# Will this change to a Trainium2 kernel pass its check?

The kernel runs 3 model parts in a row (t5enc, olmod, granited) on the 8 cores of one Trainium2 chip. It is written with Tile and Bass and kept as a source tree under src/, which a build step joins into one file. The check builds it, runs it in the instruction-level simulator with the race detector on, and compares the outputs with a reference. The source before the change passes.

## The change

~~~diff
--- a/src/granited/plan.py
+++ b/src/granited/plan.py
@@ -2,9 +2,9 @@
 from src.common.spans import A, B, C, D, E, F, G, H, I, J, K, L, M, N, O, Q, S
 from src.granited.config import BATCH, KT_PITCH
 PLACES = {
-    "kc": places(8192, K.at, I.at),
-    "wq": places(8192, K.at + 8192, D.at),
-    "wo": places(8192, K.at + 16384, B.at + 8192),
+    "kc": places(8192, D.at, I.at),
+    "wq": places(8192, K.at + 16384, K.at),
+    "wo": places(8192, K.at + 8192, B.at + 8192),
     "wk": place(G.at, 2048),
     "wv": place(G.at + 2048, 2048),
     "vc": place(G.at + 4096, 8192),
@@ -13,6 +13,7 @@
     "gains": place(H.end - 192, 192),
     "gain_g_a": place(H.end - 1216, 1024),
     "own_half": place(H.end - 1280, 64),
+    "angles_wide": place(H.end - 1792, 512),
     "wgu": places(16384, L.at, F.at, A.at, A.at + 16384),
     "wd": places(8192, F.at + 16384, M.at, C.at, C.at + 8192),
 }
@@ -23,7 +24,6 @@
     {
         "kt": 2 * BATCH * KT_PITCH, "rot_q0": 256, "rot_q1": 256, "rot_k": 256, "mask": 64, "ones_d": 256, "eps": 32, "angles": 128,
         "keep": 256, "swap": 256, "cos_sin": 32, "rot_full": 256, "rep_m": 256, "xt_in": 1024, "x_own": 512,
-        "angles_wide": 512,
     },
 )
 PLACES |= pack(
--- a/src/olmod/config.py
+++ b/src/olmod/config.py
@@ -19,7 +19,7 @@
 NT = 4
 NR = NG // NT
 NEG = -(2.0**100)
-WARM_A, WARM_B, WARM_Z, WARM_X = 6, 16, 6, 3
+WARM_A, WARM_B, WARM_Z, WARM_X = 2, 4, 6, 3
 def input_shard_spec():
     cols, own, cache = (None, EVERY), (EVERY,), (None, EVERY, None, None)
     return {
--- a/src/olmod/inputs.py
+++ b/src/olmod/inputs.py
@@ -2,13 +2,13 @@
 from src.common.types import BF16, D, F32, P
 from src.olmod.config import B, DC, FL, HD, HL, NG, NJ, NL
 PIECE = 4 * KIB
-EARLY = 8
 def load_list(k):
-    k.kc, k.vc, k.wg, k.wu = [], [], [], []
+    k.kc, k.vc, k.wg, k.wu = [], [], [None] * DC, [None] * DC
     k.wd, k.wd_tiles = [[None] * 4 for _ in range(2)], [[], []]
     units = [("w", lambda: _projections(k))]
-    units += [(which, lambda which=which, g=g: _cache(k, which, g)) for which in "kv" for g in range(NG)]
-    units.insert(1 + NG + EARLY, ("out", lambda: _out(k)))
+    units += [("k", lambda g=g: _cache(k, "k", g)) for g in range(NG)]
+    units += [("out", lambda: _out(k))]
+    units += [("v", lambda g=g: _cache(k, "v", g)) for g in range(NG)]
     units += [("mlp", lambda n=n: _mlp(k, n)) for n in range(4)]
     units += [("down", lambda: _down(k)), ("down", lambda: _last_down(k))]
     return LoadList(k.stream, k.name, units, PIECE)
@@ -37,7 +37,7 @@
     loads = []
     for place, chunks in (("gate", k.wg), ("up", k.wu)):
         t = k.sb(place, [P, 4, FL], BF16, slot=n)
-        chunks += [t[:, c, :] for c in range(4)]
+        chunks[4 * n : 4 * n + 4] = [t[:, c, :] for c in range(4)]
         loads.append(Load(t, by_partition(k.ins[f"w_{place}"], DC)[:, 4 * n : 4 * n + 4, :]))
     return loads
 def _down_rows(k):
--- a/src/olmod/plan.py
+++ b/src/olmod/plan.py
@@ -1,29 +1,33 @@
 from src.common.arena import pack, place, places
-from src.common.spans import A, B, C, D, E, F, G, H, I, J, K, L, M, N, O, Q, S
+from src.common.spans import A, B, C, D, E, F, H, I, J, K, L, M, N, O, Q, S
 from src.olmod.config import NG
 PAGE = 4096
 def _pages(span):
     return [span.at + PAGE * g for g in range(span.size // PAGE)]
-_KEYS = _pages(L) + _pages(D) + _pages(F)
-_VALUES = _pages(G)[:1] + _pages(B) + _pages(G)[1:] + _pages(K)[:4]
-assert len(_KEYS) == len(_VALUES) == NG
+_KEYS = _pages(L) + _pages(K) + _pages(D)
+assert len(_KEYS) == NG
 PLACES = {
-    "wqkv": place(K.at, 8192, 3),
+    "wqkv": places(8192, I.at, N.at, M.at),
     "k": places(PAGE, *_KEYS),
-    "v": places(PAGE, *_VALUES),
-    "kt": place(A.at, PAGE, 6),
+    "v": places(PAGE, *_KEYS),
+    "kt": place(F.at, PAGE, 6),
     "wo": place(I.at, 8192),
     "z_mine": place(I.at + PAGE, PAGE),
-    "gate": places(8192, _KEYS[0], _KEYS[4], _KEYS[8], K.at + 16384),
-    "up": places(8192, _KEYS[2], _KEYS[6], _KEYS[10], M.at),
+    "gate": places(8192, F.at, F.at + 16384, L.at, K.at),
+    "up": places(8192, F.at + 8192, M.at, L.at + 8192, K.at + 8192),
     "down": place(A.at, 8192, 3),
-    "down_f": place(_VALUES[1], PAGE),
-    "down_q": place(_VALUES[2], 2048, 2),
-    "x1n": place(_VALUES[3], PAGE),
-    "res": place(_VALUES[4], 2048),
-    "sg": place(_VALUES[5], PAGE),
+    "down_f": place(B.at, PAGE),
+    "down_q": place(B.at + PAGE, 2048, 2),
+    "x1n": place(B.at + 2 * PAGE, PAGE),
+    "res": place(B.at + 3 * PAGE, 2048),
+    "sg": place(B.at + 4 * PAGE, PAGE),
     "xn": place(J.at, PAGE),
     "gains": place(S.end - 1024, 1024),
+    "e": place(N.at, 4352),
+    "et": place(N.at + 4352, 3264),
+    "x1t": place(N.at, 1536),
+    "mt_all": place(N.at + 1536, 1536),
+    "junk": place(N.at + 3072, 256, 2),
 }
 PLACES |= pack(
     [C.whole], {"ss_all": 384, "a_all": 4096, "b_all": 4160, "z_all": 4096, "d_all": 2080, "a_mine": 512, "b_mine": 544, "ss_m": 32}
@@ -36,12 +40,11 @@
     },
 )
 PLACES |= pack(
-    [O.whole, N.whole, E.whole, (S.at, S.end - 1024)],
+    [(O.at, O.at + 3072), (S.at, S.end - 1024), (E.at + 3072, E.end)],
     {
         "xt": 1536, "sq": 384, "ss_mine": 384, "qkg": 768, "vn": 512, "ss_row": 32, "ss_junk": 384, "scales": 32, "mx": 32, "m": 32,
-        "nb": 32, "sums": 32, "den": 32, "diag_den": 384, "rden": 384, "mixt": 192, "e": 4352, "et": 3264, "mt_all": 1536,
-        "x1t": 1536, "d_mine": 544, "ss_a": 32, "r_a": 32, "diag": 96, "ss_parts": 32, "hid": (1024, 2), "hidt": (384, 2),
-        "junk": (256, 2),
+        "nb": 32, "sums": 32, "den": 32, "diag_den": 384, "rden": 384, "mixt": 192, "d_mine": 544, "ss_a": 32, "r_a": 32, "diag": 96,
+        "ss_parts": 32, "hid": (1024, 2), "hidt": (384, 2),
     },
 )
 BANKS = {
--- a/src/olmod/stages.py
+++ b/src/olmod/stages.py
@@ -32,40 +32,46 @@
 def project(k):
     transpose_x(k)
     project_qk(k)
+    k.loads.take()
     k.exchange.stack_row(k.ss_all, k.ss_mine)
-def attend(k):
+def attend(k, idle):
     build_rotation(k)
     rotate_qk(k)
     kt = {}
     for g in range(NG):
         kt[g] = keys_transpose(k, g)
+        k.loads.take()
         if g == 2:
             open_scores(k)
         if g == NT - 1:
             project_v(k)
-        if g % NT == NT - 1:
-            k.loads.take()
         if g % NT == 0 and g:
             scores(k, g // NT - 1, kt)
     row_scales(k)
     scores(k, NR - 1, kt)
     k.loads.take(2)
     softmax(k)
+    idle()
     transpose_weights(k)
     for g in range(NG):
         weighted_values(k, g)
         if g == 3:
             denominators(k)
-    k.loads.take()
+        if g in (NT - 1, 2 * NT - 1):
+            k.loads.take()
     mix_to_rows(k)
     k.exchange.gather_rows(k.a_all, k.a_mine, B)
-def feed_forward(k):
+def feed_forward(k, idle, behind_loads):
     ex = k.exchange
     build_gains(k)
+    idle()
     warm_pe(k, WARM_A, k.zeros, ring="tp")
     output_projection(k)
     ex.gather_rows(k.b_all, k.b_mine, B)
     residual_on_pe(k)
+    idle()
+    k.loads.take(2)
+    behind_loads()
     warm_pe(k, WARM_B, k.zeros, ring="tp")
     warm_pe(k, WARM_X, k.zeros, k.b_all[:].bitcast(BF16)[:, 0, :8], ring="tp")
     first_residual(k)
--- a/src/schedule.py
+++ b/src/schedule.py
@@ -26,14 +26,12 @@
     t5enc.start(enc)
     t5enc.open_attention(enc)
     t5enc.attend(enc)
-    t5enc.feed_forward(enc)
-    encoder_to_olmo(enc, olmo)
+    t5enc.feed_forward(enc, lambda: olmo.loads.take(behind=enc.last_mm))
+    idle = encoder_to_olmo(enc, olmo)
     olmod.project(olmo)
-    olmo.loads.until("mlp")
-    olmod.attend(olmo)
+    olmod.attend(olmo, idle)
     granited.prepare(gran)
-    gran.loads.take(START)
-    olmod.feed_forward(olmo)
+    olmod.feed_forward(olmo, idle, lambda: gran.loads.take(START))
     olmo_to_granite(olmo, gran)
     gran.loads.beside = t5enc_output.store_outputs(enc, enc.nc.sync)
     granited.run(gran, olmo.res)
@@ -42,21 +40,23 @@
 def encoder_to_olmo(enc, olmo):
     olmod.alloc_landing(olmo)
     t5enc_output.open_outputs(enc, olmo.landing)
-    for n in range(len(DOWN_PARTS)):
+    olmo.loads.until("out")
+    parts = iter(range(len(DOWN_PARTS)))
+    def part():
+        n = next(parts)
         t5enc_output.down_part(enc, n)
         if n == 0:
             columns_to_rows(enc.exchange, olmo.xn, enc.yown[0])
-            olmo.loads.take(7, behind=enc.down_done[n])
         t5enc_output.send_output(enc, n)
-        if n == 1:
-            olmod_inputs.load_rows(olmo)
-            olmod_consts.build_constants(olmo)
-        if n == 2:
-            olmo.loads.take(7)
-            olmod_consts.build_attention_constants(olmo)
+    part()
+    part()
+    olmod_inputs.load_rows(olmo)
+    olmod_consts.build_constants(olmo)
+    part()
+    olmod_consts.build_attention_constants(olmo)
     enc.nc.scalar.preload_act_table_set("natural_log_exp_and_others")
     olmod.alloc_sends(olmo)
-    olmo.loads.take(8)
+    return part
 def olmo_to_granite(olmo, gran):
     packed = olmod.finish(olmo, lambda: granited.while_scattered(gran), lambda: granited.while_gathered(gran))
     gran.loads.take(GATHERED, behind=packed)
--- a/src/t5enc/plan.py
+++ b/src/t5enc/plan.py
@@ -57,6 +57,6 @@
     "ss": (6, 4),
     "tot": (7,),
     "ffn": (0, 1, 2, 3),
-    "down": tuple(range(7)),
+    "down": (4, 5, 6, 5, 3, 3),
 }
 
--- a/src/t5enc/stages.py
+++ b/src/t5enc/stages.py
@@ -98,7 +98,7 @@
     ffn_matmuls(k, 0, 1, "u", second[1], (0,))
     rstd_chain(k, 0)
     k.exchange.close()
-def feed_forward(k):
+def feed_forward(k, beside):
     k.hidall = [[k.sb("hidall", [P, CORES, HALF], BF16, slot=FT * half + j) for j in range(FT)] for half in range(2)]
     k.x1all[1] = k.sb("x1all", [P, 2, CORES, HALF], BF16, slot=1)
     k.exchange.open([*k.hidall[0][:2], k.x1all[1], k.ssall[1]], sends=5)
@@ -126,6 +126,7 @@
     ffn_matmuls(k, 1, 0, "g", last[0])
     rstd_chain(k, 1)
     ffn_matmuls(k, 1, 0, "u", last[1])
+    beside()
     rstd_spread(k, 1)
     ffn_hidden(k, 1, 0, *last)
     for j in range(1, FT):
~~~

## Review

The diff moves many places in src/olmod/plan.py and src/granited/plan.py by span letters such as K, D, F and N, and the diff does not show their sizes. Which offsets and sizes do the spans have?

~~~text
$ grep -rnE . src/common/spans.py
1:from dataclasses import dataclass
2:@dataclass(frozen=True)
3:class Span:
4:    at: int
5:    size: int
6:    @property
7:    def end(self):
8:        return self.at + self.size
9:    @property
10:    def whole(self):
11:        return self.at, self.end
12:_NEXT = [0]
13:def _span(size):
14:    at = _NEXT[0]
15:    _NEXT[0] += size
16:    return Span(at, size)
17:A = _span(24576)
18:B = _span(20480)
19:C = _span(16384)
20:D = _span(8192)
21:E = _span(4096)
22:F = _span(24576)
23:G = _span(12288)
24:H = _span(3072)
25:I = _span(8192)
26:J = _span(6144)
27:K = _span(24576)
28:L = _span(16384)
29:M = _span(12288)
30:N = _span(8192)
31:O = _span(6144)
32:Q = _span(10752)
33:S = _span(5984)
34:SHARED = _span(512)
35:SBUF_BYTES = 212832
36:assert _NEXT[0] == SBUF_BYTES, _NEXT
~~~

The spans have fixed sizes: K and F 24576, L 16384, D, I and N 8192, M 12288, H 3072. Twelve pages of 4096 fill L, K and D; how place and pack work was not in this file. The granite hunk moves angles_wide into H at H.end - 1792: who else lies in H there, and where does the second pack put its tiles?

~~~text
$ cat -n src/granited/plan.py | sed -n '1,75p'
1	from src.common.arena import pack, place, places
2	from src.common.spans import A, B, C, D, E, F, G, H, I, J, K, L, M, N, O, Q, S
3	from src.granited.config import BATCH, KT_PITCH
4	PLACES = {
5	    "kc": places(8192, K.at, I.at),
6	    "wq": places(8192, K.at + 8192, D.at),
7	    "wo": places(8192, K.at + 16384, B.at + 8192),
8	    "wk": place(G.at, 2048),
9	    "wv": place(G.at + 2048, 2048),
10	    "vc": place(G.at + 4096, 8192),
11	    "wkv": place(M.at + 8192, 4096),
12	    "gain_rows": place(M.at + 8192, 4096),
13	    "gains": place(H.end - 192, 192),
14	    "gain_g_a": place(H.end - 1216, 1024),
15	    "own_half": place(H.end - 1280, 64),
16	    "wgu": places(16384, L.at, F.at, A.at, A.at + 16384),
17	    "wd": places(8192, F.at + 16384, M.at, C.at, C.at + 8192),
18	}
19	assert A.end == B.at
20	PLACES |= pack([(N.at, O.end)], {"mg": (1024, 2), "xm": (1024, 2), "hg": (2048, 2), "xa": (1024, 2), "out": 4096})
21	PLACES |= pack(
22	    [Q.whole, (B.at + 16384, B.end)],
23	    {
24	        "kt": 2 * BATCH * KT_PITCH, "rot_q0": 256, "rot_q1": 256, "rot_k": 256, "mask": 64, "ones_d": 256, "eps": 32, "angles": 128,
25	        "keep": 256, "swap": 256, "cos_sin": 32, "rot_full": 256, "rep_m": 256, "xt_in": 1024, "x_own": 512,
26	        "angles_wide": 512,
27	    },
28	)
29	PLACES |= pack(
30	    [J.whole, S.whole, E.whole, (H.at, H.end - 1280)],
31	    {
32	        "ptx": 4352, "gain_g_m": 1024, "xr": (256, 2), "qx": 2112, "xg": 1024, "qkv": 192, "vrep": 256, "p": 512, "vxp": 256,
33	        "mixn": 128, "hz": 512, "th": 512, "zu": 512, "hid": 256, "last": 128, "mix_send": (256, 2), "x_send": (128, 2),
34	        "h_send": (256, 2), "fin": 512, "diag": (128, 2), "dsum": (32, 2), "hi": (64, 2), "lo": (64, 2), "root": (128, 2),
35	        "rstd": (128, 2), "bias": (32, 2), "sums": (32, 2), "pn": (32, 2), "tot": (32, 2), "rinv": (32, 2), "pr": (32, 2), "hr": (32, 2),
36	    },
37	)
38	BANKS = {
39	    "s": (0,),
40	    "kt": (2, 3),
41	    "first": (5, 6),
42	    "mm": (4, 5, 6),
43	    "small": (7,),
44	}
~~~

H also holds gains, gain_g_a and own_half, and the pack of lines 29 to 37 keeps the region H.at to H.end - 1280, so the new angles_wide bytes lie inside that region. Does pack fill the regions in order?

~~~text
$ grep -rnE . src/common/arena.py
1:import math
2:from dataclasses import dataclass
3:import concourse.bass as bass
4:from src.common.spans import SHARED
5:from src.common.types import P, size_of
6:BANK_BYTES = 2048
7:BANKS = 8
8:@dataclass(frozen=True)
9:class Place:
10:    slots: tuple
11:    size: int
12:def place(at, size, slots=1):
13:    return Place(tuple(at + i * size for i in range(slots)), size)
14:def places(size, *at):
15:    return Place(at, size)
16:def pack(spans, sizes):
17:    spans, out = [list(s) for s in spans], {}
18:    for name, size in sizes.items():
19:        size, slots = size if isinstance(size, tuple) else (size, 1)
20:        size = -(-size // 32) * 32
21:        span = next((s for s in spans if s[1] - s[0] >= size * slots), None)
22:        assert span, f"no room for {name} ({size} x {slots}): {spans}"
23:        out[name] = place(span[0], size, slots)
24:        span[0] += size * slots
25:    return out
26:class Arena:
27:    def __init__(self, tc, stack):
28:        self.sbuf = stack.enter_context(tc.tile_pool(name="arena", bufs=1))
29:        self.psum = stack.enter_context(tc.tile_pool(name="banks", bufs=1, space=bass.MemoryType.PSUM))
30:        self.made = 0
31:    def _label(self, name):
32:        self.made += 1
33:        return f"{name}_{self.made}"
34:    def sbuf_tile(self, name, shape, dtype, at):
35:        label = self._label(name)
36:        return self.sbuf.tile(shape, dtype, name=label, tag=label, offset=at)
37:    def psum_tile(self, name, shape, dtype, bank):
38:        label = self._label(name)
39:        return self.psum.tile(shape, dtype, name=label, tag=label, offset=bank * BANK_BYTES)
40:class Plan:
(60 lines in all)
~~~

Pack is first-fit: of the pack of lines 29 to 37 J takes 6144, S 5952, E 3520, so no granited tile of it reaches H, and angles_wide meets none of them. The src/olmod/plan.py hunk and its packs decide the neighbours from olmod: which olmod tiles lie in H and N?

~~~text
$ cat -n src/olmod/plan.py | sed -n '24,70p'
24	    "sg": place(_VALUES[5], PAGE),
25	    "xn": place(J.at, PAGE),
26	    "gains": place(S.end - 1024, 1024),
27	}
28	PLACES |= pack(
29	    [C.whole], {"ss_all": 384, "a_all": 4096, "b_all": 4160, "z_all": 4096, "d_all": 2080, "a_mine": 512, "b_mine": 544, "ss_m": 32}
30	)
31	PLACES |= pack(
32	    [(J.at + PAGE, J.end), Q.whole, H.whole],
33	    {
34	        "zeros": 1024, "ident_f": 512, "ones_f": 512, "row_b": 1536, "row_g": 1024, "kt_new": 3072, "v_new": 3072,
35	        "mask_b": 1280, "qm": 768, "rot": 512, "perm_f": 384, "perm": 192, "mask_a": 64, "eps": 32, "cols": 32,
36	    },
37	)
38	PLACES |= pack(
39	    [O.whole, N.whole, E.whole, (S.at, S.end - 1024)],
40	    {
41	        "xt": 1536, "sq": 384, "ss_mine": 384, "qkg": 768, "vn": 512, "ss_row": 32, "ss_junk": 384, "scales": 32, "mx": 32, "m": 32,
42	        "nb": 32, "sums": 32, "den": 32, "diag_den": 384, "rden": 384, "mixt": 192, "e": 4352, "et": 3264, "mt_all": 1536,
43	        "x1t": 1536, "d_mine": 544, "ss_a": 32, "r_a": 32, "diag": 96, "ss_parts": 32, "hid": (1024, 2), "hidt": (384, 2),
44	        "junk": (256, 2),
45	    },
46	)
47	BANKS = {
48	    "tp": (7, 5, 6),
49	    "b": (0, 1, 2, 3, 4),
50	}
~~~

The olmod packs are printed above as they stand before the change. The diff takes olmod loads at new points of src/olmod/stages.py and calls idle inside attend: where do the functions there allocate the tile junk?

~~~text
$ cat -n src/olmod/stages.py | sed -n '1,80p'
1	from src.common.exchange import halves
2	from src.common.matmul import warm_pe
3	from src.common.types import BF16, CORES, F32, P
4	from src.olmod.attention import (
5	    denominators, keys_transpose, mix_to_rows, open_scores, scores, softmax, transpose_weights, weighted_values,
6	)
7	from src.olmod.config import B, DC, FH, HC, NG, NL, NR, NT, WARM_A, WARM_B, WARM_X, WARM_Z
8	from src.olmod.consts import build_gains, build_rotation
9	from src.olmod.mlp import down, finish_down, gate_up, silu_product, sum_partials, transpose_hidden
10	from src.olmod.oproj import first_residual, first_residual_rows, output_projection, residual_on_pe
11	from src.olmod.output import second_residual
12	from src.olmod.qkv import project_qk, project_v, rotate_qk, row_scales, transpose_x
13	from src.olmod.rows import ROW, ROWS2
14	def alloc_landing(k):
15	    k.xn = k.sb("xn", [B, CORES, NL], BF16)
16	    k.x = k.xn[:].rearrange("b r n -> b (r n)")
17	    k.ss_all = k.sb("ss_all", [CORES, 2 * B], F32)
18	    k.a_all = k.sb("a_all", [B, CORES, NL], BF16)
19	    k.b_all = k.sb("b_all", [B, CORES, ROW], F32)
20	    k.z_all = k.sb("z_all", [B, CORES, NL], BF16)
21	    k.d_all = k.sb("d_all", [ROWS2, 4, ROW], F32)
22	    k.nc.gpsimd.memset(k.d_all[:], 0.0)
23	    k.ss_m = k.sb("ss_m", [ROWS2, 1], F32)
24	    k.nc.gpsimd.memset(k.ss_m[:], 1.0)
25	    k.landing = [k.xn, k.ss_all, k.a_all, k.b_all, k.z_all, k.d_all]
26	    k.v_dram = k.nc.dram_tensor("v_new_rows", [B, NL], BF16)
27	def alloc_sends(k):
28	    k.a_mine, k.b_mine = k.sb("a_mine", [B, NL], BF16), k.sb("b_mine", [B, ROW], F32)
29	    k.hid = [k.sb("hid", [B, HC], BF16) for _ in range(2)]
30	    k.hidt = [k.sb("hidt", [P, FH, B], BF16) for _ in range(2)]
31	    k.junk = [k.sb("junk", [B, P], BF16) for _ in range(2)]
32	def project(k):
33	    transpose_x(k)
34	    project_qk(k)
35	    k.exchange.stack_row(k.ss_all, k.ss_mine)
36	def attend(k):
37	    build_rotation(k)
38	    rotate_qk(k)
39	    kt = {}
40	    for g in range(NG):
41	        kt[g] = keys_transpose(k, g)
42	        if g == 2:
43	            open_scores(k)
44	        if g == NT - 1:
45	            project_v(k)
46	        if g % NT == NT - 1:
47	            k.loads.take()
48	        if g % NT == 0 and g:
49	            scores(k, g // NT - 1, kt)
50	    row_scales(k)
51	    scores(k, NR - 1, kt)
52	    k.loads.take(2)
53	    softmax(k)
54	    transpose_weights(k)
55	    for g in range(NG):
56	        weighted_values(k, g)
57	        if g == 3:
58	            denominators(k)
59	    k.loads.take()
60	    mix_to_rows(k)
61	    k.exchange.gather_rows(k.a_all, k.a_mine, B)
62	def feed_forward(k):
63	    ex = k.exchange
64	    build_gains(k)
65	    warm_pe(k, WARM_A, k.zeros, ring="tp")
66	    output_projection(k)
67	    ex.gather_rows(k.b_all, k.b_mine, B)
68	    residual_on_pe(k)
69	    warm_pe(k, WARM_B, k.zeros, ring="tp")
70	    warm_pe(k, WARM_X, k.zeros, k.b_all[:].bitcast(BF16)[:, 0, :8], ring="tp")
71	    first_residual(k)
72	    k.nc.scalar.preload_act_table_set("silu_and_others")
73	    gate_up(k, 0, range(DC))
74	    silu_product(k, 0)
75	    gate_up(k, 1, range(DC // 2))
76	    transpose_hidden(k, 0)
77	    gate_up(k, 1, range(DC // 2, DC))
78	    silu_product(k, 1)
79	    k.nc.scalar.preload_act_table_set("natural_log_exp_and_others")
80	    down(k, range(3))
~~~

The olmod H tiles rot to cols end at H.at + 1216, below angles_wide at H.at + 1280. alloc_sends makes junk at stages.py line 31, before attend, and the change puts junk at N.at + 3072, inside e and the second wqkv slot. Where are junk, e, et, x1t, mt_all, wqkv, alloc_sends and angles_wide made, used and released in src/?

~~~text
$ grep -rnE 'junk\b|\"(e|et|x1t|mt_all|wqkv|angles_wide)\"|k\.(e|et|x1t|mt_all|wqkv|w_?qkv|angles_wide)\b|alloc_sends|\.release\(|def sb\b' src
src/olmod/stages.py:27:def alloc_sends(k):
src/olmod/stages.py:31:    k.junk = [k.sb("junk", [B, P], BF16) for _ in range(2)]
src/olmod/inputs.py:16:    k.wqkv = [k.sb("wqkv", [P, DC, NL], BF16) for _ in range(3)]
src/olmod/inputs.py:17:    return [Load(t, by_partition(k.ins[name], DC)) for t, name in zip(k.wqkv, ("w_q", "w_k", "w_v"))]
src/olmod/mlp.py:13:    steps = [[(k.x1t[:, c, :], w[c][:, cols]) for w in (k.wg, k.wu)] for c in chunks]
src/olmod/mlp.py:52:        pipe.done("sum_packed", k.d_mine, k.gains, *k.junk, *tiles)
src/olmod/rows.py:15:    square = square_rows(k.nc, mine[:, NL // 2 + n : NL // 2 + n + 1], ps[n], k.junk[n][:], k.nc.scalar)
src/olmod/plan.py:11:    "wqkv": place(K.at, 8192, 3),
src/olmod/plan.py:41:        "xt": 1536, "sq": 384, "ss_mine": 384, "qkg": 768, "vn": 512, "ss_row": 32, "ss_junk": 384, "scales": 32, "mx": 32, "m": 32,
src/olmod/plan.py:42:        "nb": 32, "sums": 32, "den": 32, "diag_den": 384, "rden": 384, "mixt": 192, "e": 4352, "et": 3264, "mt_all": 1536,
src/olmod/plan.py:43:        "x1t": 1536, "d_mine": 544, "ss_a": 32, "r_a": 32, "diag": 96, "ss_parts": 32, "hid": (1024, 2), "hidt": (384, 2),
src/olmod/plan.py:44:        "junk": (256, 2),
src/olmod/attention.py:39:    k.e = k.sb("e", [P, NJ1 * P], BF16)
src/olmod/attention.py:43:        e = k.e[:, 512 * i : 512 * i + (P if new else 512)]
src/olmod/attention.py:46:    k.et = k.sb("et", [P, NJ1, PAIRS], BF16)
src/olmod/attention.py:50:        transposes(k.nc, ps, [k.e[:, P * j : P * (j + 1)] for j in range(j0, j1)], perm)
src/olmod/attention.py:51:        k.nc.vector.tensor_copy(k.et[:, j0:j1, :], ps[:])
src/olmod/attention.py:68:    accumulate(k.nc, k.ps_mix[:, cols], [(value(j), k.et[:, j, cols]) for j in range(NJ1)])
src/olmod/qkv.py:14:    wq, wk = k.wqkv[:2]
src/olmod/qkv.py:40:    wv = k.wqkv[2]
src/olmod/qkv.py:52:    ss, junk = k.sb("ss_row", [P, 2], F32), k.sb("ss_junk", [P, B, HL], F32)
src/olmod/qkv.py:57:        nc.vector.tensor_tensor_reduce(out=junk[:], in0=spread, in1=rows, **kw)
src/olmod/oproj.py:7:    mt = k.sb("mt_all", [P, DC, B], BF16)
src/olmod/oproj.py:33:    k.x1t = k.sb("x1t", [P, DC, B], BF16)
src/olmod/oproj.py:38:        copier(nc, half)[1](k.x1t[:, part.start : part.stop, :], k.ps_x1[half][:])
src/schedule.py:58:    olmod.alloc_sends(olmo)
src/common/arena.py:49:    def sb(self, arena, name, shape, dtype, slot=None, skip=0):
src/common/program.py:29:    def sb(self, name, shape, dtype, slot=None, skip=0):
src/common/norms.py:6:def square_rows(nc, total, rows, junk, engine, scale=1.0):
src/common/norms.py:9:        return nc.vector.tensor_tensor_reduce(out=junk, in0=rows, in1=rows, **kw)
src/common/norms.py:10:    return nc.scalar.activation(junk, rows, ACT.Square, scale=scale**0.5, accum_out=total)
src/granited/consts.py:33:    wide = k.sb("angles_wide", [1, 2, 4, 32], BF16)
src/granited/plan.py:26:        "angles_wide": 512,
src/t5enc/norm.py:10:    k.junk = k.sb("junk", [P, 3, DC], BF16)
src/t5enc/norm.py:13:    junk = k.junk2 if engine is k.nc.vector else k.junk
src/t5enc/norm.py:15:        square_rows(k.nc, k.ss[:, g, tt : tt + 1], k.xraw[:, a:b, tt, :], junk[:, 0 : b - a, :], engine, 1.0 / D)
src/t5enc/plan.py:29:    "junk": place(_MIX + 23552, 1536),
~~~

junk is made in alloc_sends (schedule.py line 58) and written at src/olmod/rows.py line 15, and e at N.at is made in attention.py line 39. What do the pages on Tile say of tiles with an explicit offset whose bytes overlap, and of a release or wait at allocation?

~~~text
$ grep -rnE 'overlap|offset=|releas' docs
(library or docs, not printed)
~~~

The grep pointed to docs/trainium-docs/programming-models/02-tile.md, lines 48 to 61: tiles with offsets may overlap, and a tile's first write waits for the last use of tiles written earlier on its bytes. What happens there when an older tile is touched after a newer one on its bytes, and does the rule count writes or allocations?

~~~text
$ cat -n docs/trainium-docs/programming-models/02-tile.md | sed -n '46,76p'
(library or docs, not printed)
~~~

Lines 48 to 64 of 02-tile.md settle it by writes: a tile's first write waits for the last use of tiles written earlier on its bytes, so an older tile whose later use depends on that write would close a cycle. junk, written late, is thus no hazard by its early allocation. Which encoder tiles, still used by the delayed down parts, lie where in src/t5enc/plan.py?

~~~text
$ cat -n src/t5enc/plan.py | sed -n '1,62p'
1	from src.common.arena import pack, place, places
2	from src.common.spans import A, B, C, D, E, F, G, H, I, J, K, M, N, O, Q, S
3	from src.t5enc.config import FT, HALF, T, TT, ZW
4	_QKV = C.at + 4096
5	_MIX = F.at
6	assert J.end == K.at == _MIX + 54272
7	PLACES = {
8	    "xraw": place(A.at, 24576),
9	    "mixall": place(A.at, 12288, 2),
10	    "xgT": place(B.at, 24576),
11	    "wd": place(B.at, 20480),
12	    "wk": place(_QKV, 4096, 2),
13	    "wq": place(_QKV + 8192, 4096, 2),
14	    "wv": place(_QKV + 16384, 8192),
15	    "x1all": places(12288, M.at, C.at),
16	    "gs": place(_QKV + 8192, 4 * HALF, 2),
17	    "us": place(_QKV + 11264, 4 * HALF, 2),
18	    "ge": place(_QKV + 14336, 4 * HALF, 2),
19	    "hid": place(_QKV + 17408, 2 * HALF, 4),
20	    "yown": place(E.at, 512, 8),
21	    "kT": place(_MIX, 3072),
22	    "qT": place(_MIX + 3072, 3072),
23	    "v": place(_MIX + 6144, 3072),
24	    "Z": place(_MIX + 9216, 2 * ZW, 4),
25	    "SB": place(_MIX + 20480, 4 * T, 3),
26	    "P": place(_MIX + 29696, 2 * T, 4),
27	    "PT": place(_MIX + 35840, 4 * TT * HALF, 2),
28	    "warm": place(_MIX + 20480, 1024),
29	    "junk": place(_MIX + 23552, 1536),
30	    "junk2": place(_MIX + 35840, 1536),
31	    "hidall": places(6144, *(F.at + 6144 * j for j in range(FT)), *(A.at + 6144 * j for j in range(FT - 1)), F.at + 6144 * FT),
32	    "Rh": place(H.at, 3072),
33	    "wg": place(K.at, 20480),
34	    "wu": place(K.at + 20480, 15360),
35	    "wu_late": place(K.at + 35840, 5120),
36	    "wo": place(N.at, 8192),
37	}
38	PLACES |= pack(
39	    [(O.at, S.end)],
40	    {
41	        "xsl": 3072, "x1res": 3072, "mix": 3072, "x1g": 3072, "R": 3072, "sq": (768, 2), "flip": 256, "gT": 64, "gT2": 32,
42	        "gv": 256, "gv2": 512, "ss": 96, "ms": 32, "rstd": 32, "rstdh": 32, "hi": (32, 2), "lo": (32, 2), "mhalf": 32,
43	        "total": 32, "ssown": 1536, "ssall0": 1536, "nmax": (32, 4), "rsum": (32, 4), "probe": 32, "newton": (32, 3),
44	    },
45	)
46	assert PLACES["sq"].slots[-1] + 768 == Q.end and D.end == E.at and G.end == H.at
47	PLACES["ssall"] = places(1536, *PLACES.pop("ssall0").slots, *PLACES["R"].slots)
48	BANKS = {
49	    "warm": (2,),
50	    "gains": (3, 4),
51	    "R": (4, 5),
52	    "kq0": (0, 1, 2, 3),
53	    "xT": (4, 5, 6, 7),
54	    "acc": (7, 6),
55	    "S": (0, 2),
56	    "PT": (4, 5),
57	    "ss": (6, 4),
58	    "tot": (7,),
59	    "ffn": (0, 1, 2, 3),
60	    "down": tuple(range(7)),
61	}
~~~

The plan shows enc.wd over all of B, hidall in F, G and A, yown over E, Rh over H and x1res at O.at + 3072. Whether the idle parts still need F (kt), A, B, E, H or O.at + 3072 is open, and so are banks 3 and 5. Which tiles do down_part and send_output, from the schedule hunk, read and write?

~~~text
$ grep -rnE . src/t5enc/output.py
1:from src.common.matmul import accumulate
2:from src.common.pipeline import Pipeline
3:from src.common.types import BF16, CORES, F32, P
4:from src.t5enc.config import DC, DOWN_PARTS, FT, OUTPUT_PIECES, T, TH
5:def alloc_outputs(k):
6:    k.yall = k.nc.dram_tensor("t5enc_rows", [T, CORES - 1, DC], BF16)
7:    k.yown, k.down_done = [], []
8:def open_outputs(k, landing):
9:    alloc_outputs(k)
10:    k.exchange.open([k.yall, *landing], sends=1 + len(landing), stream="out")
11:    k.exchange.ready(landing)
12:def down_part(k, n):
13:    nc = k.nc
14:    tt, q0, q1 = DOWN_PARTS[n]
15:    half, i = divmod(tt, TH)
16:    wd = k.wd[:].rearrange("p i (q m) -> p i m q", m=2)
17:    acc = k.ps("down", [P, 2, q1 - q0], F32, slot=n)
18:    own = k.sb("yown", [P, 2 * (q1 - q0)], BF16, slot=n)
19:    with Pipeline(k, f"down_{n}") as pipe:
20:        pipe.done("summed", *k.hidall[half], k.wd, k.x1res, k.const["ident"])
21:        pipe.done("stored", acc, own)
22:        hidden = [
23:            (k.hidall[half][j][:, r, i * P : (i + 1) * P], wd[:, r * FT + j, :, q0:q1]) for j in range(FT) for r in range(CORES)
24:        ]
25:        accumulate(nc, acc[:], hidden, stop=False)
26:        for m in range(2):
27:            residual = (k.x1res[:, m, tt * P : (tt + 1) * P], k.const["ident"][:, q0:q1])
28:            last = accumulate(nc, acc[:, m, :], [residual], start=False, stop=m == 1)
29:        pipe.signal(last, "summed")
30:        pipe.wait(nc.vector, "summed")
31:        pipe.signal(nc.vector.tensor_copy(own[:].rearrange("t (q m) -> t m q", m=2), acc[:]), "stored")
32:    k.yown.append(own)
33:    k.down_done.append(pipe.section)
34:def send_output(k, n):
35:    tt, q0, q1 = DOWN_PARTS[n]
36:    rows, cols = slice(tt * P, (tt + 1) * P), slice(2 * q0, 2 * q1)
37:    every = k.yall[:] if n == len(DOWN_PARTS) - 1 else None
38:    k.exchange.to_rank0(lambda rank: k.yall[rows, rank - 1, cols], k.yown[n][:], every)
39:    k.nc.scalar.dma_start(out=k.out[rows, cols], in_=k.yown[n][:])
40:def store_outputs(k, queue):
(46 lines in all)
~~~

down_part reads hidall, wd, x1res and the ident constant, and writes yown in E and a down bank; the grep did not show store_outputs past line 40. Diff and plan put granited.prepare before two of the delayed parts, and its pack puts hid, the send tiles and others in E on the same bytes as yown. Which tiles does prepare write in src/granited/stages.py?

~~~text
$ cat -n src/granited/stages.py | sed -n '10,62p'
10	from src.granited.oproj import gather_mix, project_out
11	from src.granited.residual import add_and_gather, finish, own_slice, transpose_input, transpose_own
12	def prepare(k):
13	    load_small(k)
14	    build_constants(k)
15	    build_patterns(k)
16	    zero_backgrounds(k, ("rot_q0", [P]), ("rot_q1", [P]), ("rot_k", [P]))
17	    build_rotations(k)
18	    transpose_gains(k)
19	    k.first_gain = gain_tile(k, "g_a", 0)
20	    k.own_half = k.sb("own_half", [64 + BATCH, BATCH], BF16)
21	    select_half(k.nc, k.own_half[:], k.const["ident"], k.program.index())
22	def while_scattered(k):
23	    k.first_wkv = join_kv(k, k.w["wk", 0], k.w["wv", 0])
24	    key_blocks(k, k.w["kc", 0], ALL_BLOCKS[1::2], "first")
25	    zero_backgrounds(k, ("qx", [BATCH * 32 + 32]))
26	def while_gathered(k):
27	    zero_backgrounds(k, ("ptx", [4, 16 * 32 + 32]))
28	    key_blocks(k, k.w["kc", 0], ALL_BLOCKS[::2], "first")
29	def open_layers(k):
30	    k.landing = {}
31	    for name, shape in (("mg", [CORES, 2 * BATCH]), ("xm", [KCH, BATCH]), ("hg", [2, KCH * BATCH]), ("xa", [KCH, BATCH])):
32	        for l in range(2):
33	            k.landing[name, l] = k.sb(name, [P, *shape], BF16)
34	    k.landing["out", 0] = k.sb("out", [BATCH, D], BF16)
35	    k.exchange.open(list(k.landing.values()), sends=4 * LAYERS)
36	def run(k, halves):
37	    w = k.w
38	    k.nc.scalar.preload_act_table(ACT.Sqrt)
39	    xt, xr = transpose_input(k, halves), None
40	    own = own_slice(k, halves)
41	    for l in range(LAYERS):
42	        gain = gain_tile(k, "g_a", l) if l else k.first_gain
43	        wkv = join_kv(k, w["wk", l], w["wv", l]) if l else k.first_wkv
44	        mg, xm, hg = (k.landing[name, l % 2] for name in ("mg", "xm", "hg"))
45	        xg, parts = scaled_input(k, xt, gain, BATCH)
46	        qkv, r = project(k, xg, parts, w["wq", l], wkv)
47	        rotate(k, qkv, r)
48	        s = scores(k)
49	        vx = new_values(k, qkv, r)
50	        p, pn, sums = softmax(k, s)
51	        transpose_weights(k, p)
52	        gather_mix(k, weighted_values(k, w["vc", l], pn, sums, vx), mg)
53	        if l == 0:
54	            xr = transpose_own(k, own)
55	        gain = gain_tile(k, "g_m", l)
56	        ps, last = project_out(k, mg, w["wo", l])
57	        k.loads.batch(last)
58	        xr = add_and_gather(k, ps, xr, xm)
59	        gather_hidden(k, hidden(k, xm, gain, [w["wgu", l, half] for half in range(2)]), hg)
60	        if l + 1 < LAYERS:
61	            key_blocks(k, w["kc", l + 1], ALL_BLOCKS[:2])
62	        ps, last = down(k, hg, [w["wd", l, a] for a in range(2)])
~~~

prepare, in stages.py lines 12 to 21, calls constant builders ahead of the last two delayed parts, which read wd over all of B. Which of its packed tiles fall in B.at + 16384 hangs on BATCH and KT_PITCH; the idle parts hang on DOWN_PARTS and on olmod tiles in banks 3 and 5. Which values does src/ give BATCH, KT_PITCH and DOWN_PARTS?

~~~text
$ grep -rnE '^(KT_PITCH|BATCH|DOWN_PARTS|.*KT_PITCH.* =|HALF|.*\bHALF\b.* = [0-9])|DOWN_PARTS = |k\.ps\("?(b|tp)"|"(rep_m|xt_in|x_own|rot_full|swap|keep|cos_sin|angles)"[,\]]|ps_(x1|mix|v|own|s)\b.*=|def (ps|zero_backgrounds)' src
src/olmod/mlp.py:10:        k.ps_gu = [k.ps("b", [P, HC], F32) for _ in range(2)]
src/olmod/mlp.py:19:    tp = k.ps("tp", [P, FH, B], BF16)
src/olmod/mlp.py:28:        k.ps_z = [[k.ps("b", [P, 512], F32) for q in range(2)] for n in range(2)]
src/olmod/rows.py:11:    tiles = [k.ps("b", [P, P], F32) for _ in range(2)]
src/olmod/consts.py:13:    ps = k.ps("b", [B, 2, NL], F32)
src/olmod/consts.py:21:    ps = k.ps("b", [P, 6], F32)
src/olmod/attention.py:11:        ps = k.ps("tp", [P, n, P], BF16)
src/olmod/attention.py:18:    k.ps_s = [k.ps("b", [P, 512 if i < 4 else P], F32) for i in range(5)]
src/olmod/attention.py:49:        ps = k.ps("tp", [P, j1 - j0, PAIRS], BF16)
src/olmod/attention.py:59:    ps = k.ps("b", [P, PAIRS], F32)
src/olmod/attention.py:65:        k.ps_mix = k.ps("b", [P, PAIRS], F32)
src/olmod/attention.py:74:    ps = k.ps("tp", [B, HL, HD], BF16)
src/olmod/qkv.py:9:    ps = k.ps("tp", [P, DC, B], BF16)
src/olmod/qkv.py:15:    k.ps_qk = k.ps("b", [P, 2 * HL, B], F32)
src/olmod/qkv.py:21:    ps_ss = k.ps("b", [1, 2, B], F32)
src/olmod/qkv.py:29:    ps = k.ps("b", [P, 2 * HL, B], F32)
src/olmod/qkv.py:41:    ps_v = k.ps("tp", [B, NL], F32)
src/olmod/qkv.py:50:    ps_t = k.ps("tp", [P, 2, B], F32)
src/olmod/oproj.py:11:        ps = k.ps("tp", [P, DC // 2, B], BF16)
src/olmod/oproj.py:19:    k.ps_x1 = [k.ps("b", [P, DC // 2, B], F32) for _ in range(2)]
src/olmod/oproj.py:22:        accumulate(k.nc, k.ps_x1[c // 8][:, c % 8, :], part, start=c % 8 == 0, stop=False, skip_group_check=True)
src/olmod/oproj.py:37:            accumulate(nc, k.ps_x1[half][:, i, :], [(cols, diag[:])], start=False, skip_group_check=True)
src/common/arena.py:37:    def psum_tile(self, name, shape, dtype, bank):
src/common/arena.py:55:    def ps(self, arena, name, shape, dtype, slot=None):
src/common/program.py:31:    def ps(self, name, shape, dtype, slot=None):
src/granited/config.py:3:BATCH = 32
src/granited/config.py:8:KT_PITCH = 130
src/granited/config.py:11:BATCHES = (2, 3, 3, 4, 1, 3, 2, 4, 1, 1, 0, 0)
src/granited/consts.py:16:def zero_backgrounds(k, *shapes):
src/t5enc/config.py:5:HALF = T // 2
src/t5enc/config.py:16:DOWN_PARTS = tuple((tt, 0, P) for tt in range(TT))
~~~

The grep showed BATCH 32 and KT_PITCH 130, so granited kt is 2*32*130 = 8320 and Q's remaining 2432 hold rot_q0 to rep_m (2304); only xt_in and x_own reach B.at + 16384. It did not show TT or any bank number. The overlap that weighs most is qx at S.at..2112 against the new d_mine at S.at + 2080. Which verdict does the check give?

## Verdict

1. The change narrows olmod's third pack to O.at..3072, S and E.at + 3072. xt, sq, ss_mine and qkg (1536+384+384+768) fill O.at..3072. In S follow vn 512, ss_row 32, ss_junk 384, six of 32, diag_den 384, rden 384, mixt 192: sum 2080. d_mine gets S.at + 2080..2624. Before, it followed mixt in O.
2. In granited/plan.py:29-37, J keeps 256 after ptx, gain_g_m and xr, so qx takes S.at..2112. It shares 32 bytes with d_mine.
3. Tile makes a first write wait for the last use of earlier tiles on its bytes. while_scattered (granited/stages.py:25) zeroes qx inside olmod.finish. sum_packed (mlp.py:52) uses d_mine, likely afterwards. d_mine would then wait for qx, likely used last in granited.run, which needs finish's result: a cycle. This weighs most; finish's order was not read.
4. Closed: angles_wide, H.at + 1280, lies above olmod's H tiles (end 1216) and below own_half (1792); x1res at O.at + 3072 is clear of the pack; granited constants other than xt_in and x_own stay off wd in B.
5. Open, weighed lower: delayed parts in banks 5, 3, 3 against olmod's rings; hidall half 0 in F against kt, likely finished by part 2; junk and x1t in N against granited landings.

Forecast: deadlock.

## The check

~~~text
tile_stack_t5enc_olmod_granited.py: 49 modules, 2294 lines
E   concourse.bass_interp.DeadlockException: Deadlock detected!
E   Tile olmod_d_mine_578_5159 (needed by I-9008, InstRemoteWaitInc from src/common/pipeline.py:10) is waiting for a slot of tag 'olmod_d_mine_578' (without tag= or offset=, a tile's tag is its name) of pool 'arena' (bufs=1); live tiles on the bytes of that tag's free slots: granited_qx_576_5150.
E   If tiles on the same bytes must be live at the same time, give one of them other bytes, for example with offset= or a larger ring window.
Core 0 deadlocked waiting for tile slot olmod_d_mine_578_5159 (space=SB, bytes=69632, tag=Some("olmod_d_mine_578_arena_95")) in I-9008
(cores stuck: [0]; every core's waits and its program are in check.log)
1 failed
~~~

## Finding the cause

The check stopped at the build: the first use of d_mine waits for granited_qx_576 on its bytes, the overlap of S.at + 2080 to 2112 found in the pack. The name of d_mine carries the later number. In which order do the end of src/olmod/stages.py and its finish call the granited hooks and the d_mine writers?

~~~text
$ cat -n src/olmod/stages.py | sed -n '60,110p'
60	        if g in (NT - 1, 2 * NT - 1):
61	            k.loads.take()
62	    mix_to_rows(k)
63	    k.exchange.gather_rows(k.a_all, k.a_mine, B)
64	def feed_forward(k, idle, behind_loads):
65	    ex = k.exchange
66	    build_gains(k)
67	    idle()
68	    warm_pe(k, WARM_A, k.zeros, ring="tp")
69	    output_projection(k)
70	    ex.gather_rows(k.b_all, k.b_mine, B)
71	    residual_on_pe(k)
72	    idle()
73	    k.loads.take(2)
74	    behind_loads()
75	    warm_pe(k, WARM_B, k.zeros, ring="tp")
76	    warm_pe(k, WARM_X, k.zeros, k.b_all[:].bitcast(BF16)[:, 0, :8], ring="tp")
77	    first_residual(k)
78	    k.nc.scalar.preload_act_table_set("silu_and_others")
79	    gate_up(k, 0, range(DC))
80	    silu_product(k, 0)
81	    gate_up(k, 1, range(DC // 2))
82	    transpose_hidden(k, 0)
83	    gate_up(k, 1, range(DC // 2, DC))
84	    silu_product(k, 1)
85	    k.nc.scalar.preload_act_table_set("natural_log_exp_and_others")
86	    down(k, range(3))
87	    transpose_hidden(k, 1)
88	    down(k, range(3, FH))
89	    k.z_mine = k.sb("z_mine", [B, CORES * NL], BF16)
90	    finish_down(k)
91	def finish(k, while_scattered, while_gathered):
92	    ex, n = k.exchange, B // 2
93	    part = lambda peer, half: halves(k.z_mine, n)(half)[:, NL * peer : NL * (peer + 1)]
94	    ex.pairs(k.z_all, part, lambda rank, half: halves(k.z_all, n)(half)[:, rank, :], rows=n)
95	    first_residual_rows(k)
96	    ex.settle(k.ss_mine, k.a_mine, k.b_mine, k.z_mine)
97	    while_scattered()
98	    warm_pe(k, WARM_Z, k.zeros, ring="tp")
99	    k.d_mine = k.sb("d_mine", [B, ROW], F32)
100	    packed = sum_partials(k)
101	    place = lambda rank, half: halves(k.d_all, n, 64 * (rank // 4))(half)[:, rank % 4, :]
102	    ex.gather_pairs(k.d_all, halves(k.d_mine, n), place, rows=n)
103	    ex.close()
104	    while_gathered()
105	    second_residual(k)
106	    return packed
~~~

The listing of stages.py shows finish. One cure would start d_mine at S.at + 2112 and put below it a tile that is dead by then. Where are ss_a, r_a, diag, ss_parts and d_mine made and used in src/olmod?

~~~text
$ grep -rnE 'ss_a\b|r_a\b|"diag"|diag\b|ss_parts|d_mine|mixt' src/olmod
src/olmod/stages.py:99:    k.d_mine = k.sb("d_mine", [B, ROW], F32)
src/olmod/stages.py:102:    ex.gather_pairs(k.d_all, halves(k.d_mine, n), place, rows=n)
src/olmod/output.py:6:    parts = k.sb("ss_parts", [B, 2], F32)
src/olmod/mlp.py:52:        pipe.done("sum_packed", k.d_mine, k.gains, *k.junk, *tiles)
src/olmod/mlp.py:61:            square, scale = pack_half(k, n, ps, k.gains[:, 1, :], k.d_mine)
src/olmod/plan.py:46:        "nb": 32, "sums": 32, "den": 32, "diag_den": 384, "rden": 384, "mixt": 192, "d_mine": 544, "ss_a": 32, "r_a": 32, "diag": 96,
src/olmod/plan.py:47:        "ss_parts": 32, "hid": (1024, 2), "hidt": (384, 2),
src/olmod/attention.py:57:    diag = k.sb("diag_den", [P, PAIRS], F32)
src/olmod/attention.py:58:    scale_rows(nc, diag[:], k.perm_f[:].rearrange("p s t i -> p (s t i)"), den[:])
src/olmod/attention.py:60:    sum_partitions(nc, ps[:], [diag[:]], k.ones_f[:])
src/olmod/attention.py:71:    mt = k.sb("mixt", [P, HL, B], BF16)
src/olmod/oproj.py:26:    ss = k.sb("ss_a", [B, 1], F32)
src/olmod/oproj.py:28:    k.r_a = k.sb("r_a", [B, 1], F32)
src/olmod/oproj.py:29:    inverse_rms(k, k.r_a[:], ss[:])
src/olmod/oproj.py:31:    diag = k.sb("diag", [B, B], BF16)
src/olmod/oproj.py:32:    nc.vector.tensor_scalar(diag[:], k.ident_f[:B, :B], k.r_a[:], None, ALU.mult)
src/olmod/oproj.py:37:            accumulate(nc, k.ps_x1[half][:, i, :], [(cols, diag[:])], start=False, skip_group_check=True)
src/olmod/oproj.py:44:        k.nc.vector.scalar_tensor_tensor(k.x1n[64 * n : 64 * n + B], y, k.r_a[:], x, ALU.mult, ALU.add)
~~~

The two results showed the order: while_scattered at src/olmod/stages.py line 97 precedes the making of d_mine at line 99 and its writers, and ss_a is made and used in src/olmod/oproj.py lines 26 to 29, in the first residual. Does the kernel build and pass with ss_a placed below d_mine, so that d_mine starts at S.at + 2112?

The message names olmod_d_mine_578 waiting for granited_qx_576 on its bytes. The change narrowed the third pack of src/olmod/plan.py, so d_mine left O for S.at + 2080 to S.at + 2624, after 2080 bytes from vn to mixt. granited's pack puts qx (2112 bytes) at S.at, so the two share 32 bytes. finish in src/olmod/stages.py calls while_scattered (line 97), which zeroes qx, before it makes d_mine (line 99). The first write of d_mine must then wait for the last use of qx, likely in granited.run, which depends on olmod's result: a cycle. The line that set it off is the new span list of the pack. ss_a, 32 bytes, is used in src/olmod/oproj.py lines 26 to 29 only for r_a, before while_scattered, so it can take these bytes.

~~~diff
--- a/src/olmod/plan.py
+++ b/src/olmod/plan.py
@@ -43,7 +43,7 @@
     [(O.at, O.at + 3072), (S.at, S.end - 1024), (E.at + 3072, E.end)],
     {
         "xt": 1536, "sq": 384, "ss_mine": 384, "qkg": 768, "vn": 512, "ss_row": 32, "ss_junk": 384, "scales": 32, "mx": 32, "m": 32,
-        "nb": 32, "sums": 32, "den": 32, "diag_den": 384, "rden": 384, "mixt": 192, "d_mine": 544, "ss_a": 32, "r_a": 32, "diag": 96,
+        "nb": 32, "sums": 32, "den": 32, "diag_den": 384, "rden": 384, "mixt": 192, "ss_a": 32, "d_mine": 544, "r_a": 32, "diag": 96,
         "ss_parts": 32, "hid": (1024, 2), "hidt": (384, 2),
     },
 )
~~~

With ss_a at S.at + 2080 and d_mine at S.at + 2112 to 2656, d_mine no longer touches qx, and the tiles from r_a on keep their places. The build likely finds no cycle, and the kernel likely passes; the delayed parts' banks, not fully traced, are the remaining doubt.

~~~text
tile_stack_t5enc_olmod_granited.py: 49 modules, 2294 lines
Relative error of output 0 in the simulator: 3.908e-03
Relative error of output 1 in the simulator: 6.238e-03
Relative error of output 2 in the simulator: 7.130e-03
1 passed
~~~

## Why

The new span list of the third pack in src/olmod/plan.py put d_mine at S.at + 2080, while granited's pack puts qx, 2112 bytes, at S.at, so they share 32 bytes. In src/olmod/stages.py, finish calls while_scattered, which zeroes qx, before it makes d_mine. The build stopped with d_mine waiting for its slot while granited_qx_576 was live on those bytes. Swapping ss_a and d_mine in the pack, the one edit made, starts d_mine at S.at + 2112, and the kernel passed. That qx's later uses depend on d_mine's result was inferred, not isolated by a run. Here d_mine, made after qx was zeroed, failed where it shared bytes with qx and held where it shared none with qx, in O before the change and higher in S after the fix.

Read before the verdict: src/granited/plan.py:1-75, src/olmod/plan.py:24-70, src/olmod/stages.py:1-80, docs/trainium-docs/programming-models/02-tile.md:46-76, src/t5enc/plan.py:1-62, src/granited/stages.py:10-62.
